# Will this change to a Trainium2 kernel pass its check?

The kernel runs 3 model parts in a row (tinyllama, hgrn, minicpm2) on the 8 cores of one Trainium2 chip. It is written with Tile and Bass and kept as a source tree under src/, which a build step joins into one file. The check builds it, runs it in the instruction-level simulator with the race detector on, and compares the outputs with a reference. The source before the change passes.

## The change

~~~diff
--- a/src/common/exchange.py
+++ b/src/common/exchange.py
@@ -39,9 +39,12 @@
             self.opening.__exit__(None, None, None)
             self._open_next()
     def _settle(self, loose=LOOSE):
-        for key in list(self.unread)[: max(len(self.unread) - loose, 0)]:
-            cc, slot, count, sources = self.unread.pop(key)
-            cc.wait_inc(slot, count, acquire_for_writing=sources, block_collective=True)
+        self.free_sources(*list(self.unread)[: max(len(self.unread) - loose, 0)])
+    def free_sources(self, *names):
+        for name in names:
+            if name in self.unread:
+                cc, slot, count, sources = self.unread.pop(name)
+                cc.wait_inc(slot, count, acquire_for_writing=sources, block_collective=True)
     def finish(self):
         self._settle(0)
     def hold(self, instruction):
--- a/src/hgrn/mlp.py
+++ b/src/hgrn/mlp.py
@@ -3,22 +3,21 @@
 from src.hgrn.config import D, KT, OWNERS
 def row(cx, whole, on_pool=True):
     return norm.gathered_row(cx, cx["sums_allxg2" + whole.name][:OWNERS], D, "row4", (7,), whole.name, on_pool)
-def up(cx, part, ring, early=0):
+def up(cx, part, ring, scale=()):
     x, n = cx["xg2_all" + part.name], part.n
     hid = cx.tile("hid2", [128, 4, n], BF16, part.name)
     ktiles = [(k, x[:, k // 2, (k % 2) * n : (k % 2) * n + n]) for k in range(KT)]
-    waiting = []
     for i in (0, 2):
         ps = cx.bank([128, 2, 2, n], F32, ring)
         for j in range(2):
             for side in range(2):
                 at = side * 512 + (i + j) * 128
                 last = matmul.accumulate(cx, [(ps[:, j, side], lambda k, at=at: cx.stream.ktile("wgu2", k)[:, at : at + 128])], ktiles)
-        waiting.append((i, ps))
-        if i >= 2 * early:
-            for j, ps in waiting:
-                glu.gated(cx, ps[:], cx["row4" + part.name][:], hid[:, j : j + 2, :])
-            waiting = []
+            if j == 0:
+                yield last
+        for _ in scale:
+            pass
+        glu.gated(cx, ps[:], cx["row4" + part.name][:], hid[:, i : i + 2, :])
         yield last
 def down(cx, part, ring):
     hid, n = cx["hid2" + part.name], part.n
--- a/src/minicpm2/plan.py
+++ b/src/minicpm2/plan.py
@@ -26,7 +26,7 @@
 def _down(ins, t):
     return [(t[:], ins["minicpm2_w_down"].rearrange("(k p) n -> p k n", p=120))]
 LOADS = [
-    Load("k_past", "downB", "proj2", _past("minicpm2_k_past")),
+    Load("k_past", "downA", "proj2", _past("minicpm2_k_past")),
     Load("wq3", "tail", "qkv3", by_ktiles(KT, 320, 4, lambda ins: [(at, ins["minicpm2_w_" + x]) for at, x in ((0, "q"), (192, "k"), (256, "v"))])),
     Load("v_past", "tail", "mix", _past("minicpm2_v_past")),
     Load("wp3", "tail", "proj3", rows_192("minicpm2_w_o_own")),
--- a/src/schedule.py
+++ b/src/schedule.py
@@ -14,10 +14,10 @@
 GROUPS = (
     ("mixA", "mixB", "xg1A", "xg1 sums A", "mixC", "xg1B", "xg1 sums B", "xg1C", "xg1 sums C"),
     (
-        "part1A", "y0gA", "y0g sums A", "part1B", "part1C", "y0gB", "y0g sums B", "zA", "y0gC", "y0g sums C", "xg2A",
-        "xg2 sums A", "zB", "zT", "xg2T", "xg2 sums T", "xg2B", "xg2 sums B", "zD", "part2T", "part2A", "x3",
+        "part1A", "y0gA", "y0g sums A", "part1B", "part1C", "y0gB", "y0g sums B", "zA", "y0gC", "y0g sums C", "zB",
+        "xg2A", "zT", "xg2 sums A", "xg2T", "xg2 sums T", "xg2B", "xg2 sums B", "zD", "part2T", "part2A", "x3",
     ),
-    ("xg2D", "xg2 sums D", "m", "y0", "x4", "part2B", "part2D", "y1AB", "y2", "y1C"),
+    ("y0", "xg2D", "xg2 sums D", "m", "part2B", "x4", "part2D", "y1AB", "y2", "y1C"),
 )
 UP, DOWN = (6, 0, 1, 2), (3, 4, 5)
 ORDERED = {getattr(mybir.EngineType, e) for e in ("PE", "Activation", "DVE", "Pool", "SP")}
@@ -35,7 +35,7 @@
         with tc.manual_schedule(engines=ORDERED):
             start(cx)
             tinyllama(cx)
-            minicpm2(cx, hgrn(cx))
+            minicpm2(cx, *hgrn(cx))
             cx.exchange.finish()
 def start(cx):
     consts.warm(cx)
@@ -78,15 +78,16 @@
     some(up, 1)
     some(c, 3)
     some(up, 1)
-    go(c, up, mlp1.down(cx, A, DOWN))
+    go(c, up)
+    cx.stream.feed("k_past")
+    go(mlp1.down(cx, A, DOWN))
     some(scale, 1)
     up, summed = mlp1.up(cx, C, UP, scale), finish1.reduce(cx, A, 3)
     some(up, 2)
     cx.stream.hold(some(up, 1))
     go(summed)
 def hgrn(cx):
-    cx.stream.depth = 2
-    cx.stream.feed("k_past", "wgu2", "wd2")
+    cx.stream.feed("wgu2", "wd2")
     p2.join_ends(cx)
     go(mlp1.down(cx, B, DOWN), mlp1.down(cx, C, DOWN))
     gated, summed, turning = gates.run(cx, A, (6, 0, 1, 2, 4)), finish1.reduce(cx, B, 5), cache.turn(cx, (3, 5))
@@ -95,39 +96,40 @@
     go(gated, summed)
     some(turning, 2)
     go(scan.run(cx, A, [A]), finish1.reduce(cx, C, 3))
-    some(turning, 5)
-    a = project2.run(cx, A, A, 3)
+    some(turning, 6)
+    go(gates.run(cx, B, (6, 0, 1, 2, 4)), scan.run(cx, B, [B]))
+    a, up, sent = project2.run(cx, A, A, 3), mlp2.up(cx, A, (4, 2), mlp2.row(cx, A)), scan.run(cx, C, [TAIL, BODY])
     some(a, 2)
-    go(gates.run(cx, B, (6, 0, 1, 2, 4)), a, scan.run(cx, B, [B]), gates.run(cx, C, (5, 6, 0, 1, 2)))
-    up, sent = mlp2.up(cx, A, (4, 2), early=1), scan.run(cx, C, [TAIL, BODY])
+    go(gates.run(cx, C, (5, 6, 0, 1, 2)))
+    some(sent, 1)
+    qkv3.prepare(cx)
+    go(a, turning)
     some(up, 1)
-    some(sent, 1)
-    scale = mlp2.row(cx, A)
-    some(scale, 1)
-    qkv3.prepare(cx)
-    go(turning, scale, project2.run(cx, TAIL, C, 6), project2.run(cx, B, B, 5), up, sent)
+    go(project2.run(cx, TAIL, C, 6), project2.run(cx, B, B, 5), sent, up)
     few, down, scale = mlp2.few(cx, TAIL, (0, 1)), mlp2.down(cx, A, (2, 3, 4)), mlp2.row(cx, B)
     some(few, 1)
+    cx.stream.depth = 2
     cx.stream.feed("wq3", "v_past", "wp3")
     go(few, down)
     some(scale, 1)
-    go(finish2.reduce(cx, TAIL, TAIL, 5), scale)
-    up = mlp2.up(cx, B, (0, 1))
+    up, stored = mlp2.up(cx, B, (0, 1), scale), finish1.store(cx, 3)
     some(up, 1)
-    return up
-def minicpm2(cx, b):
+    go(finish2.reduce(cx, TAIL, TAIL, 5))
+    some(up, 2)
+    some(stored, 1)
+    return up, stored
+def minicpm2(cx, b, stored):
     asking, scored, mixed = qkv3.run(cx), scores.run(cx), mix.run(cx)
     some(asking, 1)
     cx.stream.feed("wgu3")
     go(project2.run(cx, BODY, C, 6), asking)
     some(scored, 1)
     cx.stream.feed("wd3")
-    go(b, scored, mixed)
-    scale, d, stored = mlp2.row(cx, BODY), mlp2.up(cx, BODY, (4, 5)), finish1.store(cx, 3)
+    go(b, scored, mixed, mlp2.down(cx, B, (4, 5, 6)), stored)
+    scale = mlp2.row(cx, BODY)
     some(scale, 1)
-    go(finish2.reduce(cx, A, A, 1), scale, d)
-    some(stored, 1)
-    go(project3.run(cx), mlp2.down(cx, B, (4, 5, 6)), mlp2.down(cx, BODY, (4, 5, 6)), stored)
+    go(finish2.reduce(cx, A, A, 1), mlp2.up(cx, BODY, (2, 3), scale))
+    go(project3.run(cx), mlp2.down(cx, BODY, (4, 5, 6)))
     raised = mlp3.up(cx)
     some(raised, 12)
     go(finish2.reduce(cx, B, B, 2))
--- a/src/tinyllama/mlp.py
+++ b/src/tinyllama/mlp.py
@@ -1,4 +1,5 @@
 from src.common import glu, matmul, norm, pipeline
+from src.common.chunks import C
 from src.common.ctx import ALU, BF16, F32
 from src.tinyllama.config import D, KT
 from src.tinyllama.plan import join_end
@@ -47,6 +48,8 @@
         yield last
 def down(cx, chunk, ring):
     hid, n = cx["hid1" + chunk.name], chunk.n
+    if chunk is C:
+        cx.exchange.free_sources("part1A")
     part = cx.tile("part1", [128, 8, 2, n], BF16)
     def weights(s, m, k):
         at = s * 256 + m * 128
--- a/src/tinyllama/plan.py
+++ b/src/tinyllama/plan.py
@@ -7,11 +7,11 @@
     ("gain32", 64, "in", "attn"), ("wide", 1536, "in", "attn"), ("table", 1536, "in", "attn"), ("wkv", 4096, "in", "attn"),
     ("raw", 768, "in", "attn", 2), ("both", 1536, "in", "attn", 2), ("turned", 2304, "in", "attn"), ("v", 1152, "in", "attn"),
     ("p", 1536, "in", "attn", 4), ("pT", 1536, "in", "attn", 4),
-    ("mixT", 512, "in", "upB", 3), ("mix_all", 4096, "in", "upB", 3),
+    ("mixT", 512, "in", "downB", 3), ("mix_allA", 4096, "in", "proj"), ("mix_allB", 4096, "in", "proj"), ("mix_allC", 4096, "in", "upB"),
     ("xn1", 1024, "proj", "gatesA", 3), ("xg1", 512, "proj", "gatesA", 3),
     ("xg1_allA", 4096, "in", "upA"), ("xg1_allB", 4096, "in", "upB"), ("xg1_allC", 4096, "in", "upC"),
     ("row2", 512, "upA", "upC", 3), ("hid1A", 1536, "upA", "downA"), ("hid1B", 1536, "upB", "downB"), ("hid1C", 1536, "upC", "downB"),
-    ("part1", 4096, "downA", "gatesB", 3), ("recv1A", 4096, "upA", "upC"), ("recv1B", 4096, "upA", "gatesA"), ("recv1C", 4096, "upA", "gatesA"),
+    ("part1", 4096, "downA", "gatesB", 2), ("recv1A", 4096, "upA", "upC"), ("recv1B", 4096, "upA", "gatesA"), ("recv1C", 4096, "upA", "gatesA"),
     ("y0", 512, "upC", "proj3", 3), ("y0g", 512, "upC", "tail", 3),
     ("y0g_allA", 4096, "upA", "gatesA"), ("y0g_allB", 4096, "upA", "gatesB"), ("y0g_allC", 4096, "upA", "gatesB"),
 ]
~~~

## Review

The change reorders collectives inside the second and third groups, cuts part1 to two buffers, splits mix_all into one buffer per chunk and reorders the hgrn driver. The first question is what the schedule in src/schedule.py looks like before the change, from the GROUPS tuple on through start and tinyllama.

~~~text
$ cat -n src/schedule.py | sed -n '1,80p'
1	from concourse import bass, mybir
2	from src.common import arena, consts, matmul, vectors
3	from src.common.chunks import A, ALL, B, BODY, C, TAIL
4	from src.common.ctx import BF16, F32, Ctx
5	from src.common.exchange import Exchange
6	from src.common.stream import Stream
7	from src.common.weave import run as go, some
8	from src.tinyllama import plan as p1, inputs, qkv as qkv1, attention, project as project1, mlp as mlp1, finish as finish1
9	from src.hgrn import plan as p2, gates, scan, project as project2, mlp as mlp2, finish as finish2
10	from src.minicpm2 import plan as p3, cache, qkv as qkv3, scores, mix, project as project3, mlp as mlp3, finish as finish3
11	LOADS = vectors.LOADS + p1.LOADS + p2.LOADS + p3.LOADS
12	BUFFERS = consts.BUFFERS + p1.BUFFERS + p2.BUFFERS + p3.BUFFERS + [b for load in LOADS for b in load.buffers()]
13	EXCHANGES = p1.EXCHANGES | p2.EXCHANGES | p3.EXCHANGES
14	GROUPS = (
15	    ("mixA", "mixB", "xg1A", "xg1 sums A", "mixC", "xg1B", "xg1 sums B", "xg1C", "xg1 sums C"),
16	    (
17	        "part1A", "y0gA", "y0g sums A", "part1B", "part1C", "y0gB", "y0g sums B", "zA", "y0gC", "y0g sums C", "xg2A",
18	        "xg2 sums A", "zB", "zT", "xg2T", "xg2 sums T", "xg2B", "xg2 sums B", "zD", "part2T", "part2A", "x3",
19	    ),
20	    ("xg2D", "xg2 sums D", "m", "y0", "x4", "part2B", "part2D", "y1AB", "y2", "y1C"),
21	)
22	UP, DOWN = (6, 0, 1, 2), (3, 4, 5)
23	ORDERED = {getattr(mybir.EngineType, e) for e in ("PE", "Activation", "DVE", "Pool", "SP")}
24	def run(tc, ins, outs):
25	    places = arena.solve(BUFFERS)
26	    with tc.tile_pool(name="arena", bufs=1) as sbuf, tc.psum_pool(name="banks", bufs=1) as psum:
27	        cx = Ctx(tc, dict(ins), outs, sbuf, psum, places)
28	        owned = bass.ds((cx.pid % 6) * 256, 256)
29	        for name in ("hgrn_w_o", "minicpm2_w_o"):
30	            cx.ins[name + "_own"] = cx.ins[name][:, owned]
31	        for name in vectors.OWNED:
32	            cx.ins[name + "_own"] = cx.ins[name][owned]
33	        cx.ins["tinyllama_x_own"] = cx.ins["tinyllama_x"][:, bass.ds(cx.pid * 256, 256)]
34	        cx.stream = Stream(cx, LOADS)
35	        with tc.manual_schedule(engines=ORDERED):
36	            start(cx)
37	            tinyllama(cx)
38	            minicpm2(cx, hgrn(cx))
39	            cx.exchange.finish()
40	def start(cx):
41	    consts.warm(cx)
42	    consts.identity(cx, "ident", BF16)
43	    consts.identity(cx, "ident32", F32)
44	    inputs.load(cx)
45	    cx.stream.feed("vec_rows", "wo1")
46	    cx.stream.feed("wgu1", count=4)
47	    cx.stream.feed("x_own", "own_rows", "bias_o")
48	    cx.stream.feed("wgu1", count=3)
49	    cx.stream.depth = 3
50	    cx.exchange = Exchange(cx, [[(name, EXCHANGES[name]) for name in group] for group in GROUPS])
51	def tinyllama(cx):
52	    consts.build(cx)
53	    qkv1.prepare(cx)
54	    matmul.keep_warm(cx, 7168, 4)
55	    woven = attention.run(cx)
56	    some(woven, 1)
57	    vectors.turn(cx)
58	    gates.prepare(cx)
59	    a, b, c = (project1.run(cx, chunk, n) for n, chunk in enumerate(ALL))
60	    cx.stream.hold(some(a, 1))
61	    cx.stream.feed("wgu1", count=2)
62	    go(a, woven)
63	    some(b, 3)
64	    up, scale = mlp1.up_by_rows(cx, A, (3, 4, 5)), mlp1.row(cx, A)
65	    cx.stream.hold(some(up, 1))
66	    cx.stream.feed("wgu1", "wd1", "wg2", "wp2")
67	    go(b)
68	    some(up, 6)
69	    some(scale, 1)
70	    some(up, 3)
71	    go(scale)
72	    scale = mlp1.row(cx, B)
73	    some(up, 2)
74	    some(scale, 1)
75	    some(up, 2)
76	    go(scale, up)
77	    up, scale = mlp1.up(cx, B, UP), mlp1.row(cx, C)
78	    some(up, 1)
79	    some(c, 3)
80	    some(up, 1)
~~~

Those lines showed GROUPS at lines 14-21 and the order of tinyllama as far as line 80. The next question is how the remaining lines of src/schedule.py order hgrn and minicpm2 before the change.

~~~text
$ cat -n src/schedule.py | sed -n '76,150p'
76	    go(scale, up)
77	    up, scale = mlp1.up(cx, B, UP), mlp1.row(cx, C)
78	    some(up, 1)
79	    some(c, 3)
80	    some(up, 1)
81	    go(c, up, mlp1.down(cx, A, DOWN))
82	    some(scale, 1)
83	    up, summed = mlp1.up(cx, C, UP, scale), finish1.reduce(cx, A, 3)
84	    some(up, 2)
85	    cx.stream.hold(some(up, 1))
86	    go(summed)
87	def hgrn(cx):
88	    cx.stream.depth = 2
89	    cx.stream.feed("k_past", "wgu2", "wd2")
90	    p2.join_ends(cx)
91	    go(mlp1.down(cx, B, DOWN), mlp1.down(cx, C, DOWN))
92	    gated, summed, turning = gates.run(cx, A, (6, 0, 1, 2, 4)), finish1.reduce(cx, B, 5), cache.turn(cx, (3, 5))
93	    some(gated, 2)
94	    some(summed, 1)
95	    go(gated, summed)
96	    some(turning, 2)
97	    go(scan.run(cx, A, [A]), finish1.reduce(cx, C, 3))
98	    some(turning, 5)
99	    a = project2.run(cx, A, A, 3)
100	    some(a, 2)
101	    go(gates.run(cx, B, (6, 0, 1, 2, 4)), a, scan.run(cx, B, [B]), gates.run(cx, C, (5, 6, 0, 1, 2)))
102	    up, sent = mlp2.up(cx, A, (4, 2), early=1), scan.run(cx, C, [TAIL, BODY])
103	    some(up, 1)
104	    some(sent, 1)
105	    scale = mlp2.row(cx, A)
106	    some(scale, 1)
107	    qkv3.prepare(cx)
108	    go(turning, scale, project2.run(cx, TAIL, C, 6), project2.run(cx, B, B, 5), up, sent)
109	    few, down, scale = mlp2.few(cx, TAIL, (0, 1)), mlp2.down(cx, A, (2, 3, 4)), mlp2.row(cx, B)
110	    some(few, 1)
111	    cx.stream.feed("wq3", "v_past", "wp3")
112	    go(few, down)
113	    some(scale, 1)
114	    go(finish2.reduce(cx, TAIL, TAIL, 5), scale)
115	    up = mlp2.up(cx, B, (0, 1))
116	    some(up, 1)
117	    return up
118	def minicpm2(cx, b):
119	    asking, scored, mixed = qkv3.run(cx), scores.run(cx), mix.run(cx)
120	    some(asking, 1)
121	    cx.stream.feed("wgu3")
122	    go(project2.run(cx, BODY, C, 6), asking)
123	    some(scored, 1)
124	    cx.stream.feed("wd3")
125	    go(b, scored, mixed)
126	    scale, d, stored = mlp2.row(cx, BODY), mlp2.up(cx, BODY, (4, 5)), finish1.store(cx, 3)
127	    some(scale, 1)
128	    go(finish2.reduce(cx, A, A, 1), scale, d)
129	    some(stored, 1)
130	    go(project3.run(cx), mlp2.down(cx, B, (4, 5, 6)), mlp2.down(cx, BODY, (4, 5, 6)), stored)
131	    raised = mlp3.up(cx)
132	    some(raised, 12)
133	    go(finish2.reduce(cx, B, B, 2))
134	    ab, last = finish2.store(cx, (A, B), 3), finish3.run(cx)
135	    some(ab, 1)
136	    go(raised, mlp3.down(cx))
137	    some(last, 1)
138	    d = finish2.store(cx, (C,), 4)
139	    go(finish2.reduce(cx, BODY, BODY, 2))
140	    some(d, 1)
141	    go(ab, last, d)
~~~

The question here is how src/common/exchange.py gives each collective its tile, slot, count, sources and wait, and what LOOSE, _settle, finish and hold do before the change.

~~~text
$ cat -n src/common/exchange.py | sed -n '1,80p'
1	from concourse import mybir
2	from concourse.replica_groups import get_cc_xor_peer_info
3	from src.common.ctx import F32
4	GROUPS = [list(range(8))]
5	ARMS = 256
6	FROM_ALL = "recv3"
7	DRAM = "dram"
8	SLOTS = 64
9	LOOSE = 6
10	ROWS = "R p f -> S p R f"
11	class Exchange:
12	    def __init__(self, cx, groups):
13	        self.cx, self.groups, self.at, self.todo, self.unread = cx, groups, -1, [], {}
14	        self._open_next()
15	    def _open_next(self):
16	        self.at += 1
17	        if self.at == len(self.groups):
18	            return
19	        cx, group = self.cx, self.groups[self.at]
20	        self.todo = [name for name, _ in group]
21	        self._settle()
22	        landing = [self._landing(*tile) for _, tiles in group for tile in tiles]
23	        slots = SLOTS if self.at == 0 else 2 * len(group)
24	        self.opening = cx.tc.collective(replica_groups=GROUPS, shared_outs=landing, sems=slots, stream=f"group{self.at % 2}")
25	        self.cc = self.opening.__enter__()
26	        self.free = list(self.cc.sems)
27	    def _landing(self, buffer, chunk, shape, dtype):
28	        cx = self.cx
29	        if buffer != DRAM:
30	            tile = cx.tile(buffer, shape, dtype, chunk)
31	            if buffer == FROM_ALL:
32	                cx.nc.gpsimd.memset(tile[:], 0.0)
33	            return tile[:]
34	        cx.live[DRAM + chunk] = cx.nc.dram_tensor(f"landing_{chunk}", list(shape), dtype)
35	        return cx[DRAM + chunk][:, :, :]
36	    def _sent(self, name):
37	        assert self.todo.pop(0) == name, name
38	        if not self.todo:
39	            self.opening.__exit__(None, None, None)
40	            self._open_next()
41	    def _settle(self, loose=LOOSE):
42	        for key in list(self.unread)[: max(len(self.unread) - loose, 0)]:
43	            cc, slot, count, sources = self.unread.pop(key)
44	            cc.wait_inc(slot, count, acquire_for_writing=sources, block_collective=True)
45	    def finish(self):
46	        self._settle(0)
47	    def hold(self, instruction):
48	        cx = self.cx
49	        gate = cx.nc.gpsimd.memset(cx.tile("tiny", [1, 1], F32)[:], 0.0)
50	        how = mybir.DependencyInfo(mybir.DependencyClass.Sync, mybir.DependencyReason.DATA)
51	        cx.tc.add_manual_dep(gate.ins, instruction.ins.name, how, reason="one exchange after the other")
52	    def send(self, name, parts, form="repeat"):
53	        assert self.todo[0] == name, (self.todo, name)
54	        self._settle()
55	        cc, arrived, read = self.cc, self.free.pop(), self.free.pop()
56	        total = 0
57	        for dst, src, pattern in parts:
58	            total += cc.remote_dma_broadcast_einops(dst, src, remote_sem=arrived, local_sem=read, **{form: pattern})
59	        cc.wait_inc(arrived, total, acquire=[dst for dst, _, _ in parts])
60	        count = len(parts) * self.cx.nc.gpsimd.remote_dma_broadcast_local_sem_inc
61	        self.unread[name] = (cc, read, count, [src for _, src, _ in parts])
62	        self._sent(name)
63	    def send_192(self, name, full, half, sent_full, sent_half):
64	        self.send(name, [(full, sent_full, ROWS), (half[0:64, 1:9], sent_half, ROWS), (half[64:128, 0:8], sent_half, ROWS)])
65	    def send_words(self, name, dst, src):
66	        self.send(name, [(dst[:].bitcast(F32), src[:].bitcast(F32), ROWS)])
67	    def send_to_rank0(self, name, dst, slot, src):
68	        assert self.todo[0] == name, (self.todo, name)
69	        cx, cc, arrived = self.cx, self.cc, self.free.pop()
70	        for arm in cx.tc.SwitchCoreId([mybir.EngineType.Pool], n=ARMS):
71	            rank = arm.logical % 8
72	            peer = _route(arm, rank, 0)
73	            for to, what in zip(slot(rank), src):
74	                cc.remote_dma(to, what, remote_sem=arrived, pid=peer.peer_pid, routing_id=peer.peer_routing_id, dma_engine_mask=peer.peer_dma_mask)
75	            if rank == 0:
76	                engines = len(src) * sum(bin(_route(arm, r, 0).peer_dma_mask).count("1") for r in range(8))
77	                cc.wait_inc(arrived, engines, acquire=[dst])
78	        self._sent(name)
79	def _route(arm, sender, receiver):
80	    return get_cc_xor_peer_info(arm.logical - arm.logical % 8 + sender, sender ^ receiver, node_id_4=arm.node_id_4)
~~~

src/common/exchange.py allocates landing tiles when a group opens at lines 19-26, and settles the oldest reads beyond six at lines 41-44. The question here is how src/common/ctx.py turns a tile name and a chunk into an arena placement, and how PSUM banks are chosen from a ring.

~~~text
$ cat -n src/common/ctx.py | sed -n '1,80p'
1	from concourse import mybir
2	BF16, F32, I32 = mybir.dt.bfloat16, mybir.dt.float32, mybir.dt.int32
3	ALU, ACT = mybir.AluOpType, mybir.ActivationFunctionType
4	BANK = 2048
5	class Ctx:
6	    def __init__(self, tc, ins, outs, sbuf, psum, places):
7	        self.tc, self.nc, self.ins, self.outs = tc, tc.nc, ins, outs
8	        self.sbuf, self.psum, self.places = sbuf, psum, places
9	        self.live, self.turns = {}, {}
10	        self.pid = self.nc.sync.partition_id()
11	    def tile(self, name, shape, dtype, chunk=""):
12	        place = name + chunk if name + chunk in self.places else name
13	        offset, step, slots = self.places[place]
14	        turn = self.turns.get(place, 0)
15	        self.turns[place] = turn + 1
16	        size = 2 if dtype == BF16 else 4
17	        for n in shape[1:]:
18	            size *= n
19	        assert size <= step, f"{name}: {size} bytes in a buffer of {step}"
20	        t = self.sbuf.tile(list(shape), dtype, offset=offset + (turn % slots) * step, name=f"{name}{turn}")
21	        self.live[name + chunk] = t
22	        return t
23	    def __getitem__(self, name):
24	        return self.live[name]
25	    def bank(self, shape, dtype, ring):
26	        turn = self.turns.get(ring, 0)
27	        self.turns[ring] = turn + 1
28	        return self.psum.tile(list(shape), dtype, offset=ring[turn % len(ring)] * BANK, name=f"bank{ring[turn % len(ring)]}")
~~~

The question here is what src/tinyllama/mlp.py allocates and sends in down, where the change inserts the early settle of part1A.

~~~text
$ cat -n src/tinyllama/mlp.py | sed -n '1,75p'
1	from src.common import glu, matmul, norm, pipeline
2	from src.common.ctx import ALU, BF16, F32
3	from src.tinyllama.config import D, KT
4	from src.tinyllama.plan import join_end
5	W = "wgu1"
6	def _tiles(i):
7	    return [(0, 640)] if i == 5 else [(0, i * 128), (1, 768 + i * 128)]
8	def row(cx, chunk):
9	    return norm.gathered_row(cx, cx["sums_allxg1" + chunk.name][:], D, "row2", (7,), chunk.name)
10	def _hidden(cx, chunk):
11	    hid = cx.tile("hid1", [128, 6, chunk.n], BF16, chunk.name)
12	    cx.nc.gpsimd.memset(hid[64:128, 5, :], 0.0)
13	    return hid
14	def _gated(cx, i, ps, row, hid):
15	    if i == 4:
16	        glu.gated(cx, ps[:, 0:1], row[:], hid[:, 4:5, :])
17	        glu.gated_split(cx, ps[:, 1, 0], row[:], hid[0:64, 5, :])
18	    else:
19	        glu.gated(cx, ps[:], row[:], hid[:, i : i + 2, :])
20	def up_by_rows(cx, chunk, ring):
21	    x, n = cx["xg1_all" + chunk.name], chunk.n
22	    hid = _hidden(cx, chunk)
23	    banks = [cx.bank([128, 2, 2, n], F32, (bank,)) for bank in ring]
24	    for k in range(KT):
25	        rhs = x[:, k // 2, (k % 2) * n : (k % 2) * n + n]
26	        join_end(cx, k)
27	        for i in range(6):
28	            tiles = _tiles(i)
29	            for side, at in tiles:
30	                start, stop = k == 0 and i % 2 == side == 0, k == KT - 1 and i % 2 == 1 and side == tiles[-1][0]
31	                last = cx.nc.tensor.matmul(banks[i // 2][:, i % 2, side], lhsT=cx.stream.ktile(W, k)[:, at : at + 128], rhs=rhs, start=start, stop=stop)
32	        yield last
33	    for i, ps in zip((0, 2, 4), banks):
34	        _gated(cx, i, ps, cx["row2" + chunk.name], hid)
35	def up(cx, chunk, ring, scale=()):
36	    x, n = cx["xg1_all" + chunk.name], chunk.n
37	    hid = _hidden(cx, chunk)
38	    ktiles = [(k, x[:, k // 2, (k % 2) * n : (k % 2) * n + n]) for k in range(KT)]
39	    for i in (0, 2, 4):
40	        ps = cx.bank([128, 2, 2, n], F32, ring)
41	        for j in range(2):
42	            for side, at in _tiles(i + j):
43	                last = matmul.accumulate(cx, [(ps[:, j, side], lambda k, at=at: cx.stream.ktile(W, k)[:, at : at + 128])], ktiles)
44	        for _ in scale:
45	            pass
46	        _gated(cx, i, ps, cx["row2" + chunk.name], hid)
47	        yield last
48	def down(cx, chunk, ring):
49	    hid, n = cx["hid1" + chunk.name], chunk.n
50	    part = cx.tile("part1", [128, 8, 2, n], BF16)
51	    def weights(s, m, k):
52	        at = s * 256 + m * 128
53	        return cx.stream.ktile("wd1", k)[:, at : at + 128]
54	    used = [hid, *cx.stream.arrived["wd1"]]
55	    pipeline.sums(cx, "down1", [128, 2, n], ring, 8, [(k, hid[:, k, :]) for k in range(6)], weights, used, (part, lambda s: part[:, s]))
56	    recv = cx["recv1" + chunk.name]
57	    cx.exchange.send("part1" + chunk.name, [(recv[:], part[:].rearrange("p s m t -> p s (m t)"), "R p S f -> S p R f")], form="rearrange")
58	    yield
~~~

The question here is how src/hgrn/mlp.py defines row, up, down and few before the change, and at which points each of them yields.

~~~text
$ cat -n src/hgrn/mlp.py | sed -n '1,75p'
1	from src.common import glu, matmul, norm, pipeline
2	from src.common.ctx import ACT, ALU, BF16, F32
3	from src.hgrn.config import D, KT, OWNERS
4	def row(cx, whole, on_pool=True):
5	    return norm.gathered_row(cx, cx["sums_allxg2" + whole.name][:OWNERS], D, "row4", (7,), whole.name, on_pool)
6	def up(cx, part, ring, early=0):
7	    x, n = cx["xg2_all" + part.name], part.n
8	    hid = cx.tile("hid2", [128, 4, n], BF16, part.name)
9	    ktiles = [(k, x[:, k // 2, (k % 2) * n : (k % 2) * n + n]) for k in range(KT)]
10	    waiting = []
11	    for i in (0, 2):
12	        ps = cx.bank([128, 2, 2, n], F32, ring)
13	        for j in range(2):
14	            for side in range(2):
15	                at = side * 512 + (i + j) * 128
16	                last = matmul.accumulate(cx, [(ps[:, j, side], lambda k, at=at: cx.stream.ktile("wgu2", k)[:, at : at + 128])], ktiles)
17	        waiting.append((i, ps))
18	        if i >= 2 * early:
19	            for j, ps in waiting:
20	                glu.gated(cx, ps[:], cx["row4" + part.name][:], hid[:, j : j + 2, :])
21	            waiting = []
22	        yield last
23	def down(cx, part, ring):
24	    hid, n = cx["hid2" + part.name], part.n
25	    out = cx.tile("part2", [128, 8, 2, n], BF16, part.name)
26	    cx.nc.gpsimd.memset(out[:, OWNERS:], 0.0)
27	    def weights(s, m, k):
28	        at = s * 256 + m * 128
29	        return cx.stream.ktile("wd2", k)[:, at : at + 128]
30	    used = [hid, *cx.stream.arrived["wd2"]]
31	    pipeline.sums(cx, "down2", [128, 2, n], ring, OWNERS, [(k, hid[:, k, :]) for k in range(4)], weights, used, (out, lambda s: out[:, s]))
32	    yield
33	    _send(cx, part, out)
34	    yield
35	def _send(cx, part, out):
36	    recv = cx["recv2" + part.name]
37	    cx.exchange.send("part2" + part.name, [(recv[:], out[:].rearrange("p s m t -> p s (m t)"), "R p S f -> S p R f")], form="rearrange")
38	def few(cx, part, banks):
39	    nc, x, n, scale = cx.nc, cx["xg2_all" + part.name], part.n, row(cx, part)
40	    hid = cx.tile("hid2", [128, 4, n], BF16, part.name)
41	    ktiles = [(k, x[:, k // 2, (k % 2) * n : (k % 2) * n + n]) for k in range(KT)]
42	    ps = cx.bank([128, 2, 4, n], F32, (banks[0],))
43	    for tile in range(8):
44	        side, i = tile // 4, tile % 4
45	        if tile in (1, 7):
46	            next(scale)
47	        at = side * 512 + i * 128
48	        last = matmul.accumulate(cx, [(ps[:, side, i], lambda k: cx.stream.ktile("wgu2", k)[:, at : at + 128])], ktiles)
49	    by = cx["row4" + part.name][:].unsqueeze(1).to_broadcast([128, 8, n])
50	    pre, side = cx.tile("pre", [128, 2, 4, n], F32), cx.tile("side", [128, 4, n], BF16)
51	    nc.vector.tensor_tensor(out=pre[:].rearrange("p s i t -> p (s i) t"), in0=ps[:].rearrange("p s i t -> p (s i) t"), in1=by, op=ALU.mult)
52	    nc.scalar.activation(out=side[:], in_=pre[:, 0], func=ACT.Silu)
53	    nc.vector.tensor_tensor(out=hid[:], in0=side[:], in1=pre[:, 1], op=ALU.mult)
54	    yield last
55	    out = cx.tile("part2", [128, 8, 2, n], BF16, part.name)
56	    nc.gpsimd.memset(out[:, OWNERS:], 0.0)
57	    ps = cx.bank([128, OWNERS, 2, n], F32, (banks[1],))
58	    for s in range(OWNERS):
59	        for m in range(2):
60	            at = s * 256 + m * 128
61	            matmul.accumulate(cx, [(ps[:, s, m], lambda k: cx.stream.ktile("wd2", k)[:, at : at + 128])], [(k, hid[:, k, :]) for k in range(4)])
62	    nc.vector.tensor_copy(out[:, :OWNERS], ps[:])
63	    _send(cx, part, out)
64	    yield
~~~

The lines showed that tiles rotate by turn (src/common/ctx.py lines 11-22), and that mlp generators hold banks across yields. Hazards: part1 with two buffers and bank blocking. What does weave contain?

~~~text
$ grep -rnE . src/common/weave.py
1:def run(*stages):
2:    for stage in stages:
3:        for _ in stage:
4:            pass
5:def some(stage, units):
6:    out = None
7:    for _ in range(units):
8:        out = next(stage, None)
9:    return out
~~~

Hazard: mlp2.up of B, advanced three yields, returns with bank 1 of ring (0, 1) half accumulated. Does src/minicpm2/qkv.py allocate bank 1 before that generator resumes?

~~~text
$ cat -n src/minicpm2/qkv.py | sed -n '1,75p'
1	from src.common import norm, transpose, vectors
2	from src.common.ctx import ALU, BF16, F32
3	from src.minicpm2.config import D, GROUP, KT, OWNERS, ROWS, SEQS
4	def prepare(cx):
5	    nc = cx.nc
6	    a = cx.tile("angles3", [SEQS, 2, 32], BF16)
7	    for i, name in enumerate(("minicpm2_cos", "minicpm2_sin")):
8	        nc.scalar.dma_start(out=a[:, i, :], in_=cx.ins[name][0].partition_broadcast(SEQS))
9	    nc.gpsimd.memset(cx.tile("qz", [128, 940], BF16)[:], 0.0)
10	    for name, n in (("x3", 50), ("x4", 50), ("new_v", 64), ("p_new", ROWS)):
11	        nc.gpsimd.memset(cx.tile(name, [128, n], BF16)[:], 0.0)
12	    own = cx.tile("own3", [ROWS, SEQS], BF16)
13	    nc.gpsimd.memset(own[:], 1.0)
14	    for base, step in ((0, 1), (GROUP - 1, -1)):
15	        nc.gpsimd.affine_select(out=own[:], in_=own[:], compare_op=ALU.is_ge, fill=0.0, base=base, pattern=[[-GROUP * step, SEQS]], channel_multiplier=step)
16	def gained(cx, gathered, gain, name):
17	    h = cx.tile(name, [128, OWNERS, 2, SEQS], BF16)
18	    at = vectors.ROWS[gain]
19	    g = cx["vec"][:, at : at + KT].rearrange("p (c m) -> p c m", m=2).unsqueeze(3).to_broadcast([128, OWNERS, 2, SEQS])
20	    x = gathered[:, :OWNERS, 0:48].rearrange("p c (m t) -> p c m t", m=2)
21	    cx.nc.vector.tensor_tensor(out=h[:], in0=x, in1=g, op=ALU.mult)
22	    sums = norm.total(cx, gathered[0:SEQS, :OWNERS, 48:50].bitcast(F32))
23	    return h, norm.scale_columns(cx, sums[:], D)
24	def run(cx):
25	    nc = cx.nc
26	    h, scale = gained(cx, cx["x3_all"], "minicpm2_g_a", "h3")
27	    ps = cx.bank([SEQS, 320], F32, (0,))
28	    for k in range(KT):
29	        last = nc.tensor.matmul(ps[:], lhsT=h[:, k // 2, k % 2, :], rhs=cx.stream.ktile("wq3", k), start=k == 0, stop=k == KT - 1)
30	    flat = cx.tile("flat3", [SEQS, 5, 2, 32], F32)
31	    nc.vector.tensor_scalar(out=flat[:], in0=ps[:].rearrange("t (h s e) -> t h s e", s=2, e=32), scalar1=scale[:], scalar2=None, op0=ALU.mult)
32	    nc.gpsimd.tensor_copy(cx["new_v"][:SEQS], flat[:, 4].rearrange("t s e -> t (s e)"))
33	    turned = _rotate(cx, flat)
34	    yield last
35	    _place(cx, turned)
36	def _rotate(cx, flat):
37	    nc, a = cx.nc, cx["angles3"]
38	    cos, sin = (a[:, i, :].unsqueeze(1).to_broadcast([SEQS, 8, 32]) for i in range(2))
39	    out = cx.tile("turned3", [SEQS, 4, 2, 32], BF16)
40	    heads = flat[:, 0:4].rearrange("t h s e -> t (h s) e")
41	    straight, crossed = cx.tile("rot3", [SEQS, 4, 2, 32], F32), cx.tile("rot3", [SEQS, 4, 2, 32], F32)
42	    nc.vector.tensor_tensor(out=straight[:].rearrange("t h s e -> t (h s) e"), in0=heads, in1=cos, op=ALU.mult)
43	    nc.vector.tensor_tensor(out=crossed[:].rearrange("t h s e -> t (h s) e"), in0=heads, in1=sin, op=ALU.mult)
44	    nc.vector.tensor_tensor(out=out[:, :, 0], in0=straight[:, :, 0], in1=crossed[:, :, 1], op=ALU.subtract)
45	    nc.vector.tensor_tensor(out=out[:, :, 1], in0=straight[:, :, 1], in1=crossed[:, :, 0], op=ALU.add)
46	    return out
47	def _place(cx, turned):
48	    nc, kT, qz = cx.nc, cx["kT3"], cx["qz"]
49	    ps = cx.bank([64, 4, SEQS], BF16, (1,))
50	    for n in range(4):
51	        transpose.to_bank(cx, ps[:, n, :], [(0, turned[:, n].rearrange("t s e -> t (s e)"))])
52	    for two in range(2):
53	        rows = slice(two * 64, two * 64 + 64)
54	        to = qz[rows, two * 3 : two * 3 + 936].rearrange("p (j r) -> p j r", r=78)[:, :, 0:3]
55	        src = ps[:, 0:3, two::2].rearrange("p g j -> p j g")
56	        nc.vector.tensor_scalar(out=to, in0=src, scalar1=0.125, scalar2=None, op0=ALU.mult)
57	        nc.vector.tensor_copy(kT[rows, :, 640], ps[:, 3, two::2])
~~~

Yes: src/minicpm2/qkv.py line 49 takes bank 1 in _place, which go(project2 of BODY, asking) runs before b resumes, so B's half-filled tile in bank 1 is overlaid and later still written and read. What outcome the libraries give depends on the offset allocation: what happens when a tile at an explicit offset overlays an older tile that is still used afterwards. Do the docs say how such a tile waits or when the older one ends?

~~~text
$ grep -rnE '(explicit offset|offset=|overlapping tile|older tile|same bytes|tile slot|slot is released|last use|deadlock)' docs
(library or docs, not printed)
~~~

The grep in docs pointed to docs/trainium-docs/programming-models/02-tile.md lines 48-65, where placed tiles that overlap still get waits from earlier to later tile. What is said there of an older tile that is used again after the newer tile on its bytes was written?

~~~text
$ cat -n docs/trainium-docs/programming-models/02-tile.md | sed -n '46,66p'
(library or docs, not printed)
~~~

The page says a placed tile's first write waits for the last use of tiles written earlier on its bytes, so the _place tile of bank 1 waits for B's gating, which is issued after it. One in-order engine on both sides would close a cycle. Which engine does to_bank in src/common use?

~~~text
$ grep -rnE '(def to_bank|def accumulate|def gated|def sums\(|tensor\.transpose|tensor\.matmul|cx\.bank\(|\(0, 1\)|bank\()' src
src/minicpm2/mix.py:7:    ps = cx.bank([128, BLOCKS, ROWS], BF16, (0,))
src/minicpm2/mix.py:9:        transpose.to_bank(cx, ps[:, k, :], [(0, p[:, k * 128 : k * 128 + 128])])
src/minicpm2/mix.py:12:    new = cx.bank([SEQS, ROWS], BF16, (1,))
src/minicpm2/mix.py:13:    transpose.to_bank(cx, new, [(0, spread[:])])
src/minicpm2/mix.py:18:    out = cx.bank([128, 6, 64], F32, (6,))
src/minicpm2/mix.py:25:                nc.tensor.matmul(out[32 * i : 32 * i + 3, q, :], lhsT=weights[:, 3 * b : 3 * b + 3], rhs=values, start=k == 0, stop=k == BLOCKS)
src/minicpm2/mix.py:32:    ps = cx.bank([64, 6, 128], BF16, (0,))
src/minicpm2/mix.py:34:        transpose.to_bank(cx, ps[:, q, :], [(0, m4[:, q, :])])
src/minicpm2/mlp.py:8:    gate, lift = (cx.bank([SEQS, HIDDEN], F32, (n,)) for n in (4, 5))
src/minicpm2/mlp.py:11:            last = nc.tensor.matmul(ps[:], lhsT=h[:, k // 2, k % 2, :], rhs=cx.stream.ktile("wgu3", k)[:, at : at + HIDDEN], start=k == 0, stop=k == KT - 1)
src/minicpm2/mlp.py:16:    ps = cx.bank([120, 4, SEQS], BF16, (6,))
src/minicpm2/mlp.py:18:        transpose.to_bank(cx, ps[:, k, :], [(0, hid[:, k * 120 : k * 120 + 120])])
src/minicpm2/mlp.py:23:    ps = cx.bank([128, 384], F32, (0,))
src/minicpm2/mlp.py:27:            nc.tensor.matmul(ps[32 * i : 32 * i + SEQS, :], lhsT=hid[:, k, :], rhs=cx.stream.ktile("wd3", k)[:, i * 384 : i * 384 + 384], start=k == 0, stop=k == 3)
src/minicpm2/project.py:8:    banks = [cx.bank([128, SEQS], F32, (1 + m,)) for m in range(2)]
src/minicpm2/finish.py:9:    ps = cx.bank([128, 384], F32, (1,))
src/minicpm2/finish.py:11:        nc.tensor.matmul(ps[:], lhsT=cx["ident"][:], rhs=recv[:, r, :], start=r == 0, stop=r == 7)
src/minicpm2/finish.py:16:        nc.tensor.matmul(ps[32 * i : 32 * i + SEQS, at : at + 128], lhsT=lhsT, rhs=cx["ident"][:], start=False, stop=False)
src/minicpm2/cache.py:9:        ps = cx.bank([128, BLOCKS * 128], BF16, ring)
src/minicpm2/cache.py:12:            transpose.to_bank(cx, ps, blocks, at=two * 64)
src/minicpm2/scores.py:6:    ps = cx.bank([ROWS, 1024], F32, (2,))
src/minicpm2/scores.py:9:            nc.tensor.matmul(ps[:, lo:hi], lhsT=qz[:, 72 * j : 72 * j + 72], rhs=kT[:, j, lo:hi], start=j == 0, stop=j == PAIRS - 1)
src/minicpm2/qkv.py:14:    for base, step in ((0, 1), (GROUP - 1, -1)):
src/minicpm2/qkv.py:27:    ps = cx.bank([SEQS, 320], F32, (0,))
src/minicpm2/qkv.py:29:        last = nc.tensor.matmul(ps[:], lhsT=h[:, k // 2, k % 2, :], rhs=cx.stream.ktile("wq3", k), start=k == 0, stop=k == KT - 1)
src/minicpm2/qkv.py:49:    ps = cx.bank([64, 4, SEQS], BF16, (1,))
src/minicpm2/qkv.py:51:        transpose.to_bank(cx, ps[:, n, :], [(0, turned[:, n].rearrange("t s e -> t (s e)"))])
src/schedule.py:109:    few, down, scale = mlp2.few(cx, TAIL, (0, 1)), mlp2.down(cx, A, (2, 3, 4)), mlp2.row(cx, B)
src/schedule.py:115:    up = mlp2.up(cx, B, (0, 1))
src/common/transpose.py:2:def to_bank(cx, ps, blocks, at=0):
src/common/transpose.py:6:        cx.nc.tensor.transpose(ps[at : at + m, offset : offset + k], src, cx["ident"][p : p + k, p : p + k])
src/common/norm.py:30:    ps = cx.bank([128, n], F32, ring)
src/common/norm.py:31:    nc.tensor.matmul(ps[:], lhsT=scale[:].to_broadcast([n, 128]), rhs=cx["ident32"][:n, :n], start=True, stop=True)
src/common/norm.py:37:    ps = cx.bank([tokens, 1], F32, ring)
src/common/norm.py:38:    nc.tensor.matmul(ps[:], lhsT=sums, rhs=cx["ones32"][:senders, 0:1], start=True, stop=True)
src/common/norm.py:51:    ps = cx.bank([tokens, 1], F32, ring)
src/common/norm.py:53:        nc.tensor.matmul(ps[:], lhsT=squares[:, i], rhs=cx["ones"][:], start=i == 0, stop=i == m - 1)
src/common/ctx.py:25:    def bank(self, shape, dtype, ring):
src/common/vectors.py:28:    nc, ps = cx.nc, cx.bank([128, COUNT], BF16, (7,))
src/common/vectors.py:32:        nc.tensor.transpose(ps[:, at : at + rows], t[:], cx["ident"][:rows, :rows])
(83 lines in all)
~~~

The grep answered it: src/common/transpose.py line 6 uses nc.tensor, the same engine queue as B's matmuls, which makes the bank 1 wait a cycle candidate. The bank 1 cycle now needs the engine order: src/schedule.py line 35 schedules PE under manual_schedule. Do the docs say that listed engines keep the issue order, and what a wait against it gives?

~~~text
$ grep -rnE 'manual_schedule|Deadlock detected' docs/trainium-docs/programming-models/02-tile.md
(library or docs, not printed)
~~~

The page 02-tile.md answered the question: line 184 says that under manual_schedule an engine named in engines= keeps to the order in which the kernel was written, and line 206 that the compile stops with a deadlock where a wanted pool slot is freed only by a later instruction of the same engine. The exact release rule of sent sources stays open and is weighed lower. Does the check on the changed kernel stop on the bank 1 cycle?

## Verdict

1. The change gives src/hgrn/mlp.py up an extra yield after j == 0, so a bank can be half accumulated at a yield. It also cuts part1 to two slots.
2. part1: free_sources("part1A") precedes the third allocation, which reuses A's slot (ctx.py 20).
3. Banks weigh most. Before, some(up, 1) left B's first bank fully gated. Now hgrn advances B by 1 + 2 yields: j == 0 in bank 0, bank 0 gated, j == 0 in bank 1. Bank 1 of ring (0, 1) is written but not yet gated.
4. minicpm2 then runs go(project2 of BODY, asking) before go(b, ...). _place takes bank 1 (minicpm2/qkv.py 49) and transposes on PE (transpose.py 6).
5. That first write waits for the last use of B's tile, whose remaining matmuls come later on the same ordered PE queue (schedule.py 23, 35) and whose gating needs those matmuls. The waits form a cycle, so the build likely stops.

Forecast: deadlock.

## The check

~~~text
tile_stack_tinyllama_hgrn_minicpm2.py: 42 modules, 1575 lines
E   concourse.bass_interp.DeadlockException: Deadlock detected!
E   Tile wd3.00_4134 (needed by I-7099, InstRemoteWaitInc from src/common/stream.py:39) is waiting for a slot of tag 'offset=47168 bytes=12288 bufs=1 align_bytes=32' of pool 'arena' (bufs=1); live tiles on the bytes of that tag's free slots: turned30_3969.
E   Tile bank1_4092 (needed by I-4093, InstMatmult from src/common/transpose.py:6) is waiting for a slot of tag 'offset=2048 bytes=2048 bufs=1 align_bytes=32' of pool 'banks' (bufs=1); all of that tag's slots are held by bank1_3608.
E   If the tiles on a line above must be live at the same time, raise bufs= for their tag or give some of them another tag.
E   If tiles on the same bytes must be live at the same time, give one of them other bytes, for example with offset= or a larger ring window.
Core 0 deadlocked waiting for tile slot wd3.00_4134 (space=SB, bytes=1572864, tag=Some("offset=47168 bytes=12288 bufs=1 align_bytes=32_arena_95")) in I-7099
Core 0 deadlocked waiting for tile slot bank1_4092 (space=PSUM, bytes=262144, tag=Some("offset=2048 bytes=2048 bufs=1 align_bytes=32_banks_98")) in I-4093
(cores stuck: [0]; every core's waits and its program are in check.log)
1 failed
~~~

## Finding the cause

The output names a placed tile in bank 1, bank1_4092, waiting on bank1_3608, as the verdict said; wd3.00 waits for turned30, whose readers are those blocked transposes. A ring with a free second bank would keep the early start of B. Does src/common/norm.py take any banks for gained in qkv3.run?

~~~text
$ cat -n src/common/norm.py | sed -n '1,60p'
1	from concourse import mybir
2	from src.common.ctx import ALU, F32, I32
3	EPS = 1e-6
4	def scale_columns(cx, sums, dim):
5	    nc, shape = cx.nc, list(sums.shape)
6	    mean = cx.tile("tiny", shape, F32)
7	    nc.vector.tensor_scalar(out=mean[:], in0=sums, scalar1=1.0 / dim, scalar2=EPS, op0=ALU.mult, op1=ALU.add)
8	    return rsqrt(cx, mean)
9	def inverse_root(cx, sums, dim):
10	    nc, (rows, n) = cx.nc, sums.shape
11	    lifted, out = cx.tile("tiny", [rows, n], F32), cx.tile("tiny", [rows, n], F32)
12	    nc.gpsimd.tensor_scalar(out=lifted[:], in0=sums, scalar1=dim * EPS, scalar2=None, op0=ALU.add)
13	    nc.gpsimd.tensor_tensor(out=out[:], in0=lifted[:], in1=cx["power"][:rows].to_broadcast([rows, n]), op=ALU.pow)
14	    return out
15	def rsqrt(cx, x):
16	    nc, shape = cx.nc, list(x.shape)
17	    guess, y0 = cx.tile("tiny", shape, I32), cx.tile("tiny", shape, I32)
18	    nc.vector.tensor_scalar(out=guess[:], in0=x[:].bitcast(I32), scalar1=1, scalar2=None, op0=ALU.logical_shift_right)
19	    nc.vector.tensor_scalar(out=y0[:], in0=guess[:], scalar1=-1.0, scalar2=float(0x5F1FFFF9), op0=ALU.mult, op1=ALU.add)
20	    y = y0[:].bitcast(F32)
21	    for slope, top in ((0.703952253, 0.703952253 * 2.38924456), (0.5, 1.5)):
22	        square, rest, better = (cx.tile("tiny", shape, F32) for _ in range(3))
23	        nc.vector.tensor_tensor(out=square[:], in0=y, in1=y, op=ALU.mult)
24	        nc.vector.scalar_tensor_tensor(out=rest[:], in0=square[:], scalar=-slope, in1=x[:], op0=ALU.mult, op1=ALU.mult)
25	        nc.vector.scalar_tensor_tensor(out=better[:], in0=rest[:], scalar=top, in1=y, op0=ALU.add, op1=ALU.mult)
26	        y = better[:]
27	    return better
28	def row_broadcast(cx, scale, name, ring, chunk="", by=1.0):
29	    nc, n = cx.nc, scale.shape[0]
30	    ps = cx.bank([128, n], F32, ring)
31	    nc.tensor.matmul(ps[:], lhsT=scale[:].to_broadcast([n, 128]), rhs=cx["ident32"][:n, :n], start=True, stop=True)
32	    out = cx.tile(name, [128, n], F32, chunk)
33	    nc.scalar.mul(out[:], ps[:], by)
34	    return out
35	def gathered_row(cx, sums, dim, name, ring, chunk, on_pool=True):
36	    nc, (senders, tokens) = cx.nc, sums.shape
37	    ps = cx.bank([tokens, 1], F32, ring)
38	    nc.tensor.matmul(ps[:], lhsT=sums, rhs=cx["ones32"][:senders, 0:1], start=True, stop=True)
39	    if on_pool:
40	        scale, by = cx.tile("tiny", [tokens, 1], F32), dim**0.5
41	        lifted = cx.tile("tiny", [tokens, 1], F32)
42	        nc.vector.tensor_scalar(out=lifted[:], in0=ps[:], scalar1=dim * EPS, scalar2=None, op0=ALU.add)
43	        nc.gpsimd.tensor_tensor(out=scale[:], in0=lifted[:], in1=cx["power"][:tokens], op=ALU.pow)
44	    else:
45	        scale, by = scale_columns(cx, ps[:], dim), 1.0
46	    yield
47	    row_broadcast(cx, scale, name, ring, chunk, by)
48	    yield
49	def square_sums(cx, squares, out, ring):
50	    nc, m, tokens = cx.nc, squares.shape[1], squares.shape[2]
51	    ps = cx.bank([tokens, 1], F32, ring)
52	    for i in range(m):
53	        nc.tensor.matmul(ps[:], lhsT=squares[:, i], rhs=cx["ones"][:], start=i == 0, stop=i == m - 1)
54	    nc.vector.tensor_copy(out, ps[:])
55	def total(cx, parts):
56	    out = cx.tile("tiny", [parts.shape[0], parts.shape[2]], F32)
57	    cx.nc.vector.tensor_reduce(out=out[:], in_=parts.rearrange("p r n -> p n r"), axis=mybir.AxisListType.X, op=ALU.add)
58	    return out
~~~

The scores generator is also advanced once before B resumes. Which banks does src/minicpm2/scores.py take before its first yield, and how wide are they?

~~~text
$ cat -n src/minicpm2/scores.py | sed -n '1,40p'
1	from src.common import softmax
2	from src.common.ctx import BF16, F32
3	from src.minicpm2.config import PAIRS, ROWS
4	def run(cx):
5	    nc, kT, qz = cx.nc, cx["kT3"], cx["qz"]
6	    ps = cx.bank([ROWS, 1024], F32, (2,))
7	    for lo, hi in ((0, 512), (512, 641)):
8	        for j in range(PAIRS):
9	            nc.tensor.matmul(ps[:, lo:hi], lhsT=qz[:, 72 * j : 72 * j + 72], rhs=kT[:, j, lo:hi], start=j == 0, stop=j == PAIRS - 1)
10	    p = cx.tile("p3", [ROWS, 642], BF16)
11	    softmax.normalise(cx, p[:, 0:641], softmax.exponents(cx, ps[:, 0:641], p[:, 0:641], softmax.peak(cx, ps[:, 0:641])))
12	    yield
~~~

Bank 4 is a candidate for B's second half. Which rings in src/hgrn/finish.py does the reduce of TAIL use, since it runs between the first and second advance of B?

~~~text
$ grep -rnE . src/hgrn/finish.py
1:from src.common import norm, residual
2:from src.common.chunks import TAIL, within
3:from src.common.ctx import ACT, BF16, F32
4:from src.hgrn.config import OWNERS
5:def reduce(cx, part, whole, bank):
6:    y = cx.live.get("y1") or cx.tile("y1", [128, 2, 384], BF16)
7:    old = cx["xn2" + whole.name][:, :, within(part, whole)]
8:    residual.reduce_received(cx, cx["recv2" + part.name], old, y[:, :, part.lo : part.lo + part.n], (bank,))
9:    if part is TAIL:
10:        _send_tail(cx, y[:, :, part.lo : part.lo + part.n])
11:    yield
12:def _send_tail(cx, y):
13:    nc = cx.nc
14:    x3, sq = cx["x3"], cx.tile("sq", [128, 2, 24], BF16)
15:    nc.vector.tensor_copy(x3[:, 0:48].rearrange("p (m t) -> p m t", m=2), y)
16:    nc.scalar.activation(out=sq[:], in_=y, func=ACT.Square)
17:    norm.square_sums(cx, sq[:], x3[0:24, 48:50].bitcast(F32), (7,))
18:    cx.exchange.send_words("x3", cx["x3_all"], x3)
19:def store(cx, chunks, bank):
20:    y, lo = cx["y1"], chunks[0].lo
21:    cols = [y[:, :, chunk.lo : chunk.lo + 128] for chunk in chunks]
22:    yield from residual.store(cx, "y1" + "".join(chunk.name for chunk in chunks), cols, cx.outs[1][lo : lo + 128 * len(cols)], OWNERS, (bank,))
~~~

The lines answered it: norm.py takes its bank from the ring that its caller passes, scores takes bank 2 with 4096 bytes, hence banks 2 and 3, and the reduce of TAIL takes the bank passed, 5, and its sums 7. None of these lines takes bank 4. Does giving B's second half bank 4 cure the cycle?

The message names bank1_4092, wanted by the transpose in src/common/transpose.py:6, with its slot held by bank1_3608. The tile wanted is the one that _place allocates in src/minicpm2/qkv.py line 49. The holder is the second bank of mlp2.up for B. The changed up yields after j == 0, and the changed hgrn advances B by 1 + 2 yields, so B stops with bank 1 of ring (0, 1) half accumulated. minicpm2 runs asking to its end before go(b, ...), and PE keeps the written order, so the transposes wait for matmuls and gating behind them. wd3.00 waits for turned30, which those transposes read. The ring left at (0, 1) set it off.

~~~diff
--- a/src/schedule.py
+++ b/src/schedule.py
@@ -112,7 +112,7 @@
     cx.stream.feed("wq3", "v_past", "wp3")
     go(few, down)
     some(scale, 1)
-    up, stored = mlp2.up(cx, B, (0, 1), scale), finish1.store(cx, 3)
+    up, stored = mlp2.up(cx, B, (0, 4), scale), finish1.store(cx, 3)
     some(up, 1)
     go(finish2.reduce(cx, TAIL, TAIL, 5))
     some(up, 2)
~~~

The build likely gets past the bank 1 slot, since bank 4 lies idle from the down of A until the down of B, and wd3.00 likely finds turned30 released. The check likely passes; a remaining risk is a semaphore or source-release fault that the build stop had hidden.

~~~text
tile_stack_tinyllama_hgrn_minicpm2.py: 42 modules, 1575 lines
Relative error of output 0 in the simulator: 5.338e-03
Relative error of output 1 in the simulator: 7.062e-03
Relative error of output 2 in the simulator: 7.231e-03
1 passed
~~~

## Why

The changed up in src/hgrn/mlp.py yields after j == 0, and hgrn in src/schedule.py advances B by one and then two yields. B therefore paused with its tile in bank 1, the second of ring (0, 1), half accumulated and ungated. minicpm2 ran asking to its end before go(b, ...), and _place in src/minicpm2/qkv.py took bank 1. Its PE transposes stood ahead of B's remaining matmuls in the ordered PE queue, yet needed B's tile released. The scheduler reported bank1_4092 waiting on bank1_3608. Changing only B's ring to (0, 4) made the check pass, which bears this out.

In these runs, the build deadlocked where asking took a bank holding paused B's ungated tile, and held where asking's banks held no such tile.

Read before the verdict: src/schedule.py:1-80, src/schedule.py:76-150, src/common/exchange.py:1-80, src/common/ctx.py:1-80, src/tinyllama/mlp.py:1-75, src/hgrn/mlp.py:1-75, src/minicpm2/qkv.py:1-75, docs/trainium-docs/programming-models/02-tile.md:46-66.
